# Will this change to a Trainium2 kernel pass its check?

The kernel runs 3 model parts in a row (t5enc, olmod, granited) on the 8 cores of one Trainium2 chip. It is written with Tile and Bass and kept as a source tree under src/, which a build step joins into one file. The check builds it, runs it in the instruction-level simulator with the race detector on, and compares the outputs with a reference. The source before the change passes.

## The change

~~~diff
--- a/src/common/exchange.py
+++ b/src/common/exchange.py
@@ -3,7 +3,6 @@
 from src.common.types import CORES, ENG, GROUPS
 SLOTS = "R p f -> S p R f"
 STACK = "R p f -> S (R p) f"
-SCATTER = "R p (S f) -> S p R f"
 RING = 48
 def halves(t, n, first=0):
     return lambda half: t[first + n * half : first + n * (half + 1)]
@@ -33,10 +32,6 @@
         sem = self._sem()
         inc = self.cc.remote_dma_broadcast_einops(every, mine, remote_sem=sem, repeat=pattern)
         self.cc.wait_inc(sem, inc, acquire=[every])
-    def scatter(self, every, mine, pattern=SCATTER):
-        sem = self._sem()
-        inc = self.cc.remote_dma_broadcast_einops(every, mine, remote_sem=sem, rearrange=pattern)
-        self.cc.wait_inc(sem, inc, acquire=[every])
     def _send(self, arm, sem, targets, rows):
         transfers = []
         for pa, engine, source, target in targets:
@@ -44,13 +39,16 @@
             form = bass.DmaForm("packet", rows=rows)
             transfers.append(bass.RemoteDMATransfer(dma_engine_mask=1 << engine, pieces=[([bass.Src(source)], [to])], forms=[form]))
         self.cc.remote_dma_fused(transfers)
-    def gather_pairs(self, every, source, target, rows=32):
+    def pairs(self, every, source, target, rows=32):
         sem = self._sem()
         for arm in self.tc.SwitchCoreId([ENG.Pool], n=128):
             mine = rank_of(arm)
-            sends = [(pa, e, source(h), target(mine, h)) for pa, engines in peers_of(arm) for h, e in enumerate(engines)]
+            peers = enumerate(peers_of(arm))
+            sends = [(pa, e, source(peer, h), target(mine, h)) for peer, (pa, engines) in peers for h, e in enumerate(engines)]
             self._send(arm, sem, sends, rows)
         self.cc.wait_inc(sem, 2 * CORES, acquire=[every[:]])
+    def gather_pairs(self, every, source, target, rows=32):
+        self.pairs(every, lambda peer, half: source(half), target, rows)
     def to_rank0(self, target, mine, every=None):
         if self.parts == 0:
             self.far = self._sem()
--- a/src/common/handover.py
+++ b/src/common/handover.py
@@ -1,13 +1,19 @@
 import concourse.bass as bass
-from src.common.types import D, I32
+from src.common.types import I32, OWN
 def columns_to_rows(exchange, rows, mine):
     exchange.gather(rows[:], mine[: rows.shape[0], :])
-def halves_to_rows(nc, rows, halves, n):
-    half = D // 2
-    flat = halves[:].rearrange("p r n -> p (r n)")
-    nc.vector.tensor_copy(rows[:n, :half], flat[:n])
-    nc.scalar.copy(rows[:n, half:], flat[64 : 64 + n])
-def copy_own(nc, out, every, width):
-    pid = nc.gpsimd.partition_id()
+def halves_to_columns(nc, ps, halves, n, ident):
+    flat, chunks = halves[:].rearrange("p r n -> p (r n)"), ps.shape[1]
+    for c in range(chunks):
+        for first in (0, 64):
+            rows = slice(first, first + n)
+            nc.tensor.transpose(ps[first : first + 64, c, :], flat[rows, c::chunks], ident[rows, rows])
+def own_of_halves(nc, out, halves, pid):
+    flat, n = halves[:].rearrange("p r n -> p (r n)"), out.shape[0]
+    nc.gpsimd.tensor_copy(out.bitcast(I32), flat[:n, bass.ds((pid % 4) * OWN, OWN)].bitcast(I32))
+def select_half(nc, out, ident, pid):
+    rows, n = out.shape
+    nc.gpsimd.tensor_copy(out, ident[:rows, bass.ds((pid // 4) * 64, n)])
+def copy_own(nc, out, every, width, pid):
     nc.gpsimd.tensor_copy(out.bitcast(I32), every[:, bass.ds(pid * width, width)].bitcast(I32))
 
--- a/src/common/program.py
+++ b/src/common/program.py
@@ -9,6 +9,11 @@
         self.exchange = Exchange(tc)
         self.sems = {}
         self.const = {}
+        self.pid = None
+    def index(self):
+        if self.pid is None:
+            self.pid = self.nc.gpsimd.partition_id()
+        return self.pid
     def sem(self, name):
         if name not in self.sems:
             self.sems[name] = self.tc.alloc_semaphore(name)
--- a/src/granited/config.py
+++ b/src/granited/config.py
@@ -6,7 +6,6 @@
 E = 64
 HID = 512
 KT_PITCH = 130
-ROWS = BATCH + 2 * LAYERS
 EPS = 1e-5
 START, FIRST = 4, 12
 BATCHES = (2, 3, 3, 3, 2, 3, 3, 2, 0, 0, 0, 0)
--- a/src/granited/consts.py
+++ b/src/granited/consts.py
@@ -1,4 +1,5 @@
 from src.common.consts import filled, rotation, rows_to_columns
+from src.common.transpose import columns, transposes
 from src.common.types import BF16, D, F32, P
 from src.granited.config import BATCH, E, EPS, KCH, KT_PITCH, LAYERS
 def build_constants(k):
@@ -44,6 +45,11 @@
     v.tensor_copy(k.rot_q0[0:64], full[0:64])
     k.nc.scalar.copy(k.rot_q1[64:128], full[64:128])
     v.tensor_scalar_mul(k.rot_k[0:64], full[0:64], 8.0)
+def transpose_gains(k):
+    ps = k.ps("mm", [P, KCH, 2 * LAYERS], BF16)
+    transposes(k.nc, ps, columns(k.gain_rows, KCH), k.const["ident"])
+    k.gains = k.sb("gains", [P, KCH, 2 * LAYERS], BF16)
+    k.nc.vector.tensor_copy(k.gains[:], ps[:])
 def gain_tile(k, name, layer):
     t = k.sb("gain_" + name, [P, KCH, BATCH], BF16)
     row = layer + (LAYERS if name == "g_m" else 0)
--- a/src/granited/inputs.py
+++ b/src/granited/inputs.py
@@ -1,6 +1,6 @@
 from src.common.stream import Load, LoadList, by_chunk, by_partition
 from src.common.types import BF16, OWN, P
-from src.granited.config import BATCH, BATCHES, E, HID, KCH, LAYERS, ROWS
+from src.granited.config import BATCHES, E, HID, KCH, LAYERS
 def load_list(k):
     k.w, units = {}, []
     for l in range(LAYERS):
@@ -35,11 +35,10 @@
     t = _tile(k, ("wd", l, a), "wd", [KCH, OWN], 2 * (l % 2) + a)
     return [Load(t, k.ins["w_down"][l].rearrange("(a p c) n -> a p c n", a=2, c=KCH)[a])]
 def load_small(k):
-    k.rows = k.sb("rows", [ROWS, KCH * P], BF16)
+    k.gain_rows = k.sb("gain_rows", [2 * LAYERS, KCH * P], BF16)
     k.angles = k.sb("angles", [1, 2, 32], BF16)
     loads = [Load(k.angles, k.ins[name][:, :], part=k.angles[:, i, :]) for i, name in enumerate(("cos", "sin"))]
     for i, name in enumerate(("g_a", "g_m")):
-        first = BATCH + LAYERS * i
-        loads.append(Load(k.rows, k.ins[name][:, :], part=k.rows[first : first + LAYERS, :]))
+        loads.append(Load(k.gain_rows, k.ins[name][:, :], part=k.gain_rows[LAYERS * i : LAYERS * (i + 1), :]))
     k.stream.small("granited_rows", loads, k.nc.scalar)
 
--- a/src/granited/keys.py
+++ b/src/granited/keys.py
@@ -3,10 +3,10 @@
 from src.common.types import BF16, P
 from src.granited.config import E, KCH
 ALL_BLOCKS = [(t, h) for t in range(2) for h in range(2)]
-def key_blocks(k, kc, blocks):
+def key_blocks(k, kc, blocks, ring="kt"):
     nc, kt = k.nc, k.kt
     copied = ["copied_dve", "copied_act"]
-    banks = [k.ps("kt", [P, 8, P], BF16) for _ in range(min(2, len(blocks)))]
+    banks = [k.ps(ring, [P, 8, P], BF16) for _ in range(min(2, len(blocks)))]
     out = []
     with Pipeline(k, "key_blocks") as pipe:
         pipe.done("turned", kc, k.const["ident"])
--- a/src/granited/plan.py
+++ b/src/granited/plan.py
@@ -9,7 +9,10 @@
     "wv": place(G.at + 2048, 2048),
     "vc": place(G.at + 4096, 8192),
     "wkv": place(M.at + 8192, 4096),
-    "rows": place(M.at + 8192, 4096),
+    "gain_rows": place(M.at + 8192, 4096),
+    "gains": place(H.end - 192, 192),
+    "gain_g_a": place(H.end - 1216, 1024),
+    "own_half": place(H.end - 1280, 64),
     "wgu": places(16384, L.at, F.at, A.at, A.at + 16384),
     "wd": places(8192, F.at + 16384, M.at, C.at, C.at + 8192),
 }
@@ -19,12 +22,12 @@
     [Q.whole, (B.at + 16384, B.end)],
     {
         "kt": 2 * BATCH * KT_PITCH, "rot_q0": 256, "rot_q1": 256, "rot_k": 256, "mask": 64, "ones_d": 256, "eps": 32, "angles": 128,
-        "keep": 256, "swap": 256, "cos_sin": 32, "rot_full": 256, "rep_m": 256, "gains": 192, "xt_in": 1024, "x_own": 512,
-        "angles_wide": 512, "gain_g_a": 1024,
+        "keep": 256, "swap": 256, "cos_sin": 32, "rot_full": 256, "rep_m": 256, "xt_in": 1024, "x_own": 512,
+        "angles_wide": 512,
     },
 )
 PLACES |= pack(
-    [J.whole, S.whole, E.whole, H.whole],
+    [J.whole, S.whole, E.whole, (H.at, H.end - 1280)],
     {
         "ptx": 4352, "gain_g_m": 1024, "xr": (256, 2), "qx": 2112, "xg": 1024, "qkv": 192, "vrep": 256, "p": 512, "vxp": 256,
         "mixn": 128, "hz": 512, "th": 512, "zu": 512, "hid": 256, "last": 128, "mix_send": (256, 2), "x_send": (128, 2),
@@ -35,6 +38,7 @@
 BANKS = {
     "s": (0,),
     "kt": (2, 3),
+    "first": (5, 6),
     "mm": (4, 5, 6),
     "small": (7,),
 }
--- a/src/granited/residual.py
+++ b/src/granited/residual.py
@@ -1,25 +1,24 @@
 from src.common.exchange import halves
-from src.common.handover import copy_own
+from src.common.handover import halves_to_columns, own_of_halves
+from src.common.matmul import accumulate
 from src.common.transpose import columns, transposes
 from src.common.types import ALU, BF16, F32, OWN, P
-from src.granited.config import BATCH, KCH, LAYERS, ROWS
-def transpose_input(k):
-    nc = k.nc
-    ps = k.ps("mm", [P, KCH, ROWS], BF16)
-    transposes(nc, ps, columns(k.rows, KCH), k.const["ident"])
-    k.gains = k.sb("gains", [P, KCH, 2 * LAYERS], BF16)
-    nc.vector.tensor_copy(k.gains[:], ps[:, :, BATCH:ROWS])
+from src.granited.config import BATCH, KCH
+def transpose_input(k, halves):
+    ps = k.ps("mm", [P, KCH, BATCH], BF16)
+    halves_to_columns(k.nc, ps, halves, BATCH, k.const["ident"])
     xt = k.sb("xt_in", [P, KCH, BATCH], BF16)
-    nc.vector.tensor_copy(xt[:], ps[:, :, 0:BATCH])
+    k.nc.vector.tensor_copy(xt[:], ps[:])
     return xt
-def own_slice(k):
-    own = k.sb("x_own", [BATCH, OWN], BF16)
-    copy_own(k.nc, own[:], k.rows[0:BATCH, :], OWN)
+def own_slice(k, halves):
+    own = k.sb("x_own", [64 + BATCH, OWN], BF16)
+    own_of_halves(k.nc, own[:], halves, k.program.index())
     return own
 def transpose_own(k, own):
     nc = k.nc
-    ps = k.ps("mm", [P, 2, BATCH], BF16)
-    transposes(nc, ps, columns(own, 2), k.const["ident"])
+    ps = k.ps("mm", [P, 2, BATCH], F32)
+    for part, cols in enumerate(columns(own, 2)):
+        accumulate(nc, ps[:, part, :], [(cols, k.own_half[:])])
     xr = k.sb("xr", [P, 2, BATCH], F32)
     nc.vector.tensor_copy(xr[:], ps[:])
     return xr
--- a/src/granited/stages.py
+++ b/src/granited/stages.py
@@ -1,7 +1,8 @@
+from src.common.handover import select_half
 from src.common.types import ACT, BF16, CORES, D, P
 from src.granited.attention import new_values, project, rotate, scores, softmax, transpose_weights, weighted_values
 from src.granited.config import BATCH, KCH, LAYERS
-from src.granited.consts import build_constants, build_patterns, build_rotations, gain_tile, zero_backgrounds
+from src.granited.consts import build_constants, build_patterns, build_rotations, gain_tile, transpose_gains, zero_backgrounds
 from src.granited.inputs import load_small
 from src.granited.keys import ALL_BLOCKS, join_kv, key_blocks
 from src.granited.mlp import down, gather_hidden, hidden
@@ -14,6 +15,17 @@
     build_patterns(k)
     zero_backgrounds(k, ("rot_q0", [P]), ("rot_q1", [P]), ("rot_k", [P]))
     build_rotations(k)
+    transpose_gains(k)
+    k.first_gain = gain_tile(k, "g_a", 0)
+    k.own_half = k.sb("own_half", [64 + BATCH, BATCH], BF16)
+    select_half(k.nc, k.own_half[:], k.const["ident"], k.program.index())
+def while_scattered(k):
+    k.first_wkv = join_kv(k, k.w["wk", 0], k.w["wv", 0])
+    key_blocks(k, k.w["kc", 0], ALL_BLOCKS[:2], "first")
+    zero_backgrounds(k, ("qx", [BATCH * 32 + 32]))
+def while_gathered(k):
+    zero_backgrounds(k, ("ptx", [4, 16 * 32 + 32]))
+    key_blocks(k, k.w["kc", 0], ALL_BLOCKS[2:], "first")
 def open_layers(k):
     k.landing = {}
     for name, shape in (("mg", [CORES, 2 * BATCH]), ("xm", [KCH, BATCH]), ("hg", [2, KCH * BATCH]), ("xa", [KCH, BATCH])):
@@ -21,22 +33,18 @@
             k.landing[name, l] = k.sb(name, [P, *shape], BF16)
     k.landing["out", 0] = k.sb("out", [BATCH, D], BF16)
     k.exchange.open(list(k.landing.values()), sends=4 * LAYERS)
-def run(k):
+def run(k, halves):
     w = k.w
     k.nc.scalar.preload_act_table(ACT.Sqrt)
-    zero_backgrounds(k, ("qx", [BATCH * 32 + 32]), ("ptx", [4, 16 * 32 + 32]))
-    own = own_slice(k)
-    xt, xr = transpose_input(k), None
+    xt, xr = transpose_input(k, halves), None
+    own = own_slice(k, halves)
     for l in range(LAYERS):
         if l == LAYERS - 1:
             k.last()
-        gain = gain_tile(k, "g_a", l)
-        wkv = join_kv(k, w["wk", l], w["wv", l]) if l else None
+        gain = gain_tile(k, "g_a", l) if l else k.first_gain
+        wkv = join_kv(k, w["wk", l], w["wv", l]) if l else k.first_wkv
         mg, xm, hg = (k.landing[name, l % 2] for name in ("mg", "xm", "hg"))
         xg, parts = scaled_input(k, xt, gain, BATCH)
-        if l == 0:
-            key_blocks(k, w["kc", 0], ALL_BLOCKS)
-            wkv = join_kv(k, w["wk", 0], w["wv", 0])
         qkv, r = project(k, xg, parts, w["wq", l], wkv)
         rotate(k, qkv, r)
         s = scores(k)
--- a/src/olmod/config.py
+++ b/src/olmod/config.py
@@ -19,7 +19,7 @@
 NT = 4
 NR = NG // NT
 NEG = -(2.0**100)
-WARM_A, WARM_B, WARM_Z, WARM_X = 28, 27, 12, 3
+WARM_A, WARM_B, WARM_Z, WARM_X = 28, 27, 6, 3
 def input_shard_spec():
     cols, own, cache = (None, EVERY), (EVERY,), (None, EVERY, None, None)
     return {
--- a/src/olmod/stages.py
+++ b/src/olmod/stages.py
@@ -82,18 +82,20 @@
     down(k, range(3, FH))
     k.z_mine = k.sb("z_mine", [B, CORES * NL], BF16)
     finish_down(k)
-def finish(k):
-    ex = k.exchange
-    ex.scatter(k.z_all[:], k.z_mine[:])
+def finish(k, while_scattered, while_gathered):
+    ex, n = k.exchange, B // 2
+    part = lambda peer, half: halves(k.z_mine, n)(half)[:, NL * peer : NL * (peer + 1)]
+    ex.pairs(k.z_all, part, lambda rank, half: halves(k.z_all, n)(half)[:, rank, :], rows=n)
     first_residual_rows(k)
     ex.settle(k.ss_mine, k.a_mine, k.b_mine, k.z_mine)
+    while_scattered()
     warm_pe(k, WARM_Z, k.zeros, ring="tp")
     k.d_mine = k.sb("d_mine", [B, ROW], F32)
     packed = sum_partials(k)
-    n = B // 2
     place = lambda rank, half: halves(k.d_all, n, 64 * (rank // 4))(half)[:, rank % 4, :]
     ex.gather_pairs(k.d_all, halves(k.d_mine, n), place, rows=n)
     ex.close()
+    while_gathered()
     second_residual(k)
     return packed
 
--- a/src/schedule.py
+++ b/src/schedule.py
@@ -1,10 +1,10 @@
 from src.common.consts import build_shared
-from src.common.handover import columns_to_rows, halves_to_rows
+from src.common.handover import columns_to_rows
 from src.common.program import Layer, Program
 from src.granited import inputs as granited_inputs
 from src.granited import plan as granited_plan
 from src.granited import stages as granited
-from src.granited.config import BATCH, FIRST, START
+from src.granited.config import FIRST, START
 from src.olmod import consts as olmod_consts
 from src.olmod import inputs as olmod_inputs
 from src.olmod import output as olmod_output
@@ -36,7 +36,7 @@
     olmod.feed_forward(olmo)
     olmo_to_granite(olmo, gran)
     gran.last = lambda: t5enc_output.store_outputs(enc, enc.nc.sync)
-    granited.run(gran)
+    granited.run(gran, olmo.res)
     for layer in (enc, olmo, gran):
         layer.loads.close()
 def encoder_to_olmo(enc, olmo):
@@ -58,9 +58,8 @@
     olmod.alloc_sends(olmo)
     olmo.loads.take(8)
 def olmo_to_granite(olmo, gran):
-    packed = olmod.finish(olmo)
+    packed = olmod.finish(olmo, lambda: granited.while_scattered(gran), lambda: granited.while_gathered(gran))
     gran.loads.take(FIRST - START, behind=packed)
     granited.open_layers(gran)
-    halves_to_rows(gran.nc, gran.rows, olmo.res, BATCH)
     olmod_output.store(olmo, olmo.nc.scalar)
 
--- a/src/t5enc/inputs.py
+++ b/src/t5enc/inputs.py
@@ -62,5 +62,5 @@
     return [Load(k.wd, src[:, a : a + 2, :], part=dst[:, a : a + 2, :]) for a in range(0, CORES, 2)]
 def copy_own_columns(k):
     k.xsl = k.sb("xsl", [P, TT, DC], BF16)
-    copy_own(k.nc, k.xsl[:].rearrange("p t d -> p (t d)"), k.xraw[:].rearrange("p c t d -> p (c t d)"), TT * DC)
+    copy_own(k.nc, k.xsl[:].rearrange("p t d -> p (t d)"), k.xraw[:].rearrange("p c t d -> p (c t d)"), TT * DC, k.program.index())
 
~~~

## Review

The change moves granite preparation into the olmod finish phase and replaces scatter with pair sends. This read is to find out in src/olmod/stages.py which tiles z_all and d_all are and what engine work precedes finish.

~~~text
$ cat -n src/olmod/stages.py | sed -n '1,80p'
1	from src.common.exchange import STACK, halves
2	from src.common.matmul import warm_pe
3	from src.common.types import BF16, CORES, F32, P
4	from src.olmod.attention import (
5	    denominators, keys_transpose, mix_to_rows, open_scores, scores, softmax, transpose_weights, weighted_values,
6	)
7	from src.olmod.config import B, DC, FH, HC, NG, NL, NR, NT, WARM_A, WARM_B, WARM_X, WARM_Z
8	from src.olmod.consts import build_gains, build_rotation
9	from src.olmod.mlp import down, finish_down, gate_up, silu_product, sum_partials, transpose_hidden
10	from src.olmod.oproj import first_residual, first_residual_rows, output_projection, residual_on_pe
11	from src.olmod.output import second_residual
12	from src.olmod.qkv import project_qk, project_v, rotate_qk, row_scales, transpose_x
13	from src.olmod.rows import ROW, ROWS2
14	def alloc_landing(k):
15	    k.xn = k.sb("xn", [B, CORES, NL], BF16)
16	    k.x = k.xn[:].rearrange("b r n -> b (r n)")
17	    k.ss_all = k.sb("ss_all", [CORES, 2 * B], F32)
18	    k.a_all = k.sb("a_all", [B, CORES, NL], BF16)
19	    k.b_all = k.sb("b_all", [B, CORES, ROW], F32)
20	    k.z_all = k.sb("z_all", [B, CORES, NL], BF16)
21	    k.d_all = k.sb("d_all", [ROWS2, 4, ROW], F32)
22	    k.nc.gpsimd.memset(k.d_all[:], 0.0)
23	    k.ss_m = k.sb("ss_m", [ROWS2, 1], F32)
24	    k.nc.gpsimd.memset(k.ss_m[:], 1.0)
25	    k.landing = [k.xn, k.ss_all, k.a_all, k.b_all, k.z_all, k.d_all]
26	    k.v_dram = k.nc.dram_tensor("v_new_rows", [B, NL], BF16)
27	def alloc_sends(k):
28	    k.a_mine, k.b_mine = k.sb("a_mine", [B, NL], BF16), k.sb("b_mine", [B, ROW], F32)
29	    k.hid = [k.sb("hid", [B, HC], BF16) for _ in range(2)]
30	    k.hidt = [k.sb("hidt", [P, FH, B], BF16) for _ in range(2)]
31	    k.junk = [k.sb("junk", [B, P], BF16) for _ in range(2)]
32	def project(k):
33	    transpose_x(k)
34	    project_qk(k)
35	    k.exchange.gather(k.ss_all[:], k.ss_mine[:], STACK)
36	def attend(k):
37	    build_rotation(k)
38	    rotate_qk(k)
39	    kt = {}
40	    for g in range(NG):
41	        kt[g] = keys_transpose(k, g)
42	        if g == 2:
43	            open_scores(k)
44	        if g == NT - 1:
45	            project_v(k)
46	        if g % NT == NT - 1:
47	            k.loads.take()
48	        if g % NT == 0 and g:
49	            scores(k, g // NT - 1, kt)
50	    row_scales(k)
51	    scores(k, NR - 1, kt)
52	    k.loads.take(2)
53	    softmax(k)
54	    transpose_weights(k)
55	    for g in range(NG):
56	        weighted_values(k, g)
57	        if g == 3:
58	            denominators(k)
59	    k.loads.take()
60	    mix_to_rows(k)
61	    k.exchange.gather(k.a_all[:], k.a_mine[:])
62	def feed_forward(k):
63	    ex = k.exchange
64	    build_gains(k)
65	    warm_pe(k, WARM_A, k.zeros, ring="tp")
66	    output_projection(k)
67	    ex.gather(k.b_all[:], k.b_mine[:])
68	    residual_on_pe(k)
69	    warm_pe(k, WARM_B, k.zeros, ring="tp")
70	    warm_pe(k, WARM_X, k.zeros, k.b_all[:].bitcast(BF16)[:, 0, :8], ring="tp")
71	    first_residual(k)
72	    k.nc.scalar.preload_act_table_set("silu_and_others")
73	    gate_up(k, 0, range(DC))
74	    silu_product(k, 0)
75	    gate_up(k, 1, range(DC // 2))
76	    transpose_hidden(k, 0)
77	    gate_up(k, 1, range(DC // 2, DC))
78	    silu_product(k, 1)
79	    k.nc.scalar.preload_act_table_set("natural_log_exp_and_others")
80	    down(k, range(3))
~~~

d_all is zeroed by a gpsimd memset at line 22. Hazards named: granite tiles placed over live olmod tiles, PSUM banks 2, 3, 5 and 6 shared with olmod rings, gpsimd and PE order, the lifetime of res. This call is to find out in src/schedule.py in what order the layers are prepared, run, loaded and handed over, and when granite load batches are taken.

~~~text
$ cat -n src/schedule.py | sed -n '1,70p'
1	from src.common.consts import build_shared
2	from src.common.handover import columns_to_rows, halves_to_rows
3	from src.common.program import Layer, Program
4	from src.granited import inputs as granited_inputs
5	from src.granited import plan as granited_plan
6	from src.granited import stages as granited
7	from src.granited.config import BATCH, FIRST, START
8	from src.olmod import consts as olmod_consts
9	from src.olmod import inputs as olmod_inputs
10	from src.olmod import output as olmod_output
11	from src.olmod import plan as olmod_plan
12	from src.olmod import stages as olmod
13	from src.t5enc import inputs as t5enc_inputs
14	from src.t5enc import output as t5enc_output
15	from src.t5enc import plan as t5enc_plan
16	from src.t5enc import stages as t5enc
17	from src.t5enc.config import DOWN_PARTS
18	def run(tc, stack, ins, outs):
19	    program = Program(tc, stack)
20	    enc = Layer(program, "t5enc", t5enc_plan.PLACES, t5enc_plan.BANKS, ins, outs[0])
21	    olmo = Layer(program, "olmod", olmod_plan.PLACES, olmod_plan.BANKS, ins, outs[1])
22	    gran = Layer(program, "granited", granited_plan.PLACES, granited_plan.BANKS, ins, outs[2])
23	    enc.loads, olmo.loads, gran.loads = t5enc_inputs.load_list(enc), olmod_inputs.load_list(olmo), granited_inputs.load_list(gran)
24	    stack.enter_context(tc.manual_schedule())
25	    build_shared(program)
26	    t5enc.start(enc)
27	    t5enc.open_attention(enc)
28	    t5enc.attend(enc)
29	    t5enc.feed_forward(enc)
30	    encoder_to_olmo(enc, olmo)
31	    olmod.project(olmo)
32	    olmo.loads.until("mlp")
33	    olmod.attend(olmo)
34	    granited.prepare(gran)
35	    gran.loads.take(START)
36	    olmod.feed_forward(olmo)
37	    olmo_to_granite(olmo, gran)
38	    gran.last = lambda: t5enc_output.store_outputs(enc, enc.nc.sync)
39	    granited.run(gran)
40	    for layer in (enc, olmo, gran):
41	        layer.loads.close()
42	def encoder_to_olmo(enc, olmo):
43	    olmod.alloc_landing(olmo)
44	    t5enc_output.open_outputs(enc, olmo.landing)
45	    for n in range(len(DOWN_PARTS)):
46	        t5enc_output.down_part(enc, n)
47	        if n == 0:
48	            columns_to_rows(enc.exchange, olmo.xn, enc.yown[0])
49	            olmo.loads.take(7, behind=enc.down_done[n])
50	        t5enc_output.send_output(enc, n)
51	        if n == 1:
52	            olmod_inputs.load_rows(olmo)
53	            olmod_consts.build_constants(olmo)
54	        if n == 2:
55	            olmo.loads.take(7)
56	            olmod_consts.build_attention_constants(olmo)
57	    enc.nc.scalar.preload_act_table_set("natural_log_exp_and_others")
58	    olmod.alloc_sends(olmo)
59	    olmo.loads.take(8)
60	def olmo_to_granite(olmo, gran):
61	    packed = olmod.finish(olmo)
62	    gran.loads.take(FIRST - START, behind=packed)
63	    granited.open_layers(gran)
64	    halves_to_rows(gran.nc, gran.rows, olmo.res, BATCH)
65	    olmod_output.store(olmo, olmo.nc.scalar)
~~~

This call is to find out where src/granited/plan.py places its tiles and banks: which regions hold gain_rows, gains, kt and qx.

~~~text
$ cat -n src/granited/plan.py | sed -n '1,60p'
1	from src.common.arena import pack, place, places
2	from src.common.spans import A, B, C, D, E, F, G, H, I, J, K, L, M, N, O, Q, S
3	from src.granited.config import BATCH, KT_PITCH
4	PLACES = {
5	    "kc": places(8192, K.at, I.at),
6	    "wq": places(8192, K.at + 8192, D.at),
7	    "wo": places(8192, K.at + 16384, B.at + 8192),
8	    "wk": place(G.at, 2048),
9	    "wv": place(G.at + 2048, 2048),
10	    "vc": place(G.at + 4096, 8192),
11	    "wkv": place(M.at + 8192, 4096),
12	    "rows": place(M.at + 8192, 4096),
13	    "wgu": places(16384, L.at, F.at, A.at, A.at + 16384),
14	    "wd": places(8192, F.at + 16384, M.at, C.at, C.at + 8192),
15	}
16	assert A.end == B.at
17	PLACES |= pack([(N.at, O.end)], {"mg": (1024, 2), "xm": (1024, 2), "hg": (2048, 2), "xa": (1024, 2), "out": 4096})
18	PLACES |= pack(
19	    [Q.whole, (B.at + 16384, B.end)],
20	    {
21	        "kt": 2 * BATCH * KT_PITCH, "rot_q0": 256, "rot_q1": 256, "rot_k": 256, "mask": 64, "ones_d": 256, "eps": 32, "angles": 128,
22	        "keep": 256, "swap": 256, "cos_sin": 32, "rot_full": 256, "rep_m": 256, "gains": 192, "xt_in": 1024, "x_own": 512,
23	        "angles_wide": 512, "gain_g_a": 1024,
24	    },
25	)
26	PLACES |= pack(
27	    [J.whole, S.whole, E.whole, H.whole],
28	    {
29	        "ptx": 4352, "gain_g_m": 1024, "xr": (256, 2), "qx": 2112, "xg": 1024, "qkv": 192, "vrep": 256, "p": 512, "vxp": 256,
30	        "mixn": 128, "hz": 512, "th": 512, "zu": 512, "hid": 256, "last": 128, "mix_send": (256, 2), "x_send": (128, 2),
31	        "h_send": (256, 2), "fin": 512, "diag": (128, 2), "dsum": (32, 2), "hi": (64, 2), "lo": (64, 2), "root": (128, 2),
32	        "rstd": (128, 2), "bias": (32, 2), "sums": (32, 2), "pn": (32, 2), "tot": (32, 2), "rinv": (32, 2), "pr": (32, 2), "hr": (32, 2),
33	    },
34	)
35	BANKS = {
36	    "s": (0,),
37	    "kt": (2, 3),
38	    "mm": (4, 5, 6),
39	    "small": (7,),
40	}
~~~

Granite wkv and gain_rows share M.at+8192, and ptx and qx lie in J, S, E or H. This call is to find out what src/olmod/plan.py places in those regions and which PSUM banks it names.

~~~text
$ cat -n src/olmod/plan.py | sed -n '1,60p'
1	from src.common.arena import pack, place, places
2	from src.common.spans import A, B, C, D, E, F, G, H, I, J, K, L, M, N, O, Q, S
3	from src.olmod.config import NG
4	PAGE = 4096
5	def _pages(span):
6	    return [span.at + PAGE * g for g in range(span.size // PAGE)]
7	_KEYS = _pages(L) + _pages(D) + _pages(F)
8	_VALUES = _pages(G)[:1] + _pages(B) + _pages(G)[1:] + _pages(K)[:4]
9	assert len(_KEYS) == len(_VALUES) == NG
10	PLACES = {
11	    "wqkv": place(K.at, 8192, 3),
12	    "k": places(PAGE, *_KEYS),
13	    "v": places(PAGE, *_VALUES),
14	    "kt": place(A.at, PAGE, 6),
15	    "wo": place(I.at, 8192),
16	    "z_mine": place(I.at + PAGE, PAGE),
17	    "gate": places(8192, _KEYS[0], _KEYS[4], _KEYS[8], K.at + 16384),
18	    "up": places(8192, _KEYS[2], _KEYS[6], _KEYS[10], M.at),
19	    "down": place(A.at, 8192, 3),
20	    "down_f": place(_VALUES[1], PAGE),
21	    "down_q": place(_VALUES[2], 2048, 2),
22	    "x1n": place(_VALUES[3], PAGE),
23	    "res": place(_VALUES[4], 2048),
24	    "sg": place(_VALUES[5], PAGE),
25	    "xn": place(J.at, PAGE),
26	}
27	PLACES |= pack(
28	    [C.whole], {"ss_all": 384, "a_all": 4096, "b_all": 4160, "z_all": 4096, "d_all": 2080, "a_mine": 512, "b_mine": 544, "ss_m": 32}
29	)
30	PLACES |= pack(
31	    [(J.at + PAGE, J.end), Q.whole, H.whole],
32	    {
33	        "zeros": 1024, "ident_f": 512, "ones_f": 512, "row_b": 1536, "row_g": 1024, "kt_new": 3072, "v_new": 3072,
34	        "mask_b": 1280, "qm": 768, "rot": 512, "perm_f": 384, "perm": 192, "mask_a": 64, "eps": 32, "cols": 32,
35	    },
36	)
37	PLACES |= pack(
38	    [O.whole, N.whole, E.whole, S.whole],
39	    {
40	        "xt": 1536, "sq": 384, "ss_mine": 384, "qkg": 768, "vn": 512, "ss_row": 32, "ss_junk": 384, "scales": 32, "mx": 32, "m": 32,
41	        "nb": 32, "sums": 32, "den": 32, "diag_den": 384, "rden": 384, "mixt": 192, "e": 4352, "et": 3264, "mt_all": 1536,
42	        "x1t": 1536, "d_mine": 544, "ss_a": 32, "r_a": 32, "diag": 96, "ss_parts": 32, "hid": (1024, 2), "hidt": (384, 2),
43	        "junk": (256, 2), "gains": 1024,
44	    },
45	)
46	BANKS = {
47	    "tp": (7, 5, 6),
48	    "b": (0, 1, 2, 3, 4),
49	}
~~~

This call is to find out in src/common/arena.py how places are allocated and how a slot is chosen.

~~~text
$ cat -n src/common/arena.py | sed -n '1,80p'
1	import math
2	from dataclasses import dataclass
3	import concourse.bass as bass
4	from src.common.spans import SHARED
5	from src.common.types import P, size_of
6	BANK_BYTES = 2048
7	BANKS = 8
8	@dataclass(frozen=True)
9	class Place:
10	    slots: tuple
11	    size: int
12	def place(at, size, slots=1):
13	    return Place(tuple(at + i * size for i in range(slots)), size)
14	def places(size, *at):
15	    return Place(at, size)
16	def pack(spans, sizes):
17	    spans, out = [list(s) for s in spans], {}
18	    for name, size in sizes.items():
19	        size, slots = size if isinstance(size, tuple) else (size, 1)
20	        size = -(-size // 32) * 32
21	        span = next((s for s in spans if s[1] - s[0] >= size * slots), None)
22	        assert span, f"no room for {name} ({size} x {slots}): {spans}"
23	        out[name] = place(span[0], size, slots)
24	        span[0] += size * slots
25	    return out
26	class Arena:
27	    def __init__(self, tc, stack):
28	        self.sbuf = stack.enter_context(tc.tile_pool(name="arena", bufs=1))
29	        self.psum = stack.enter_context(tc.tile_pool(name="banks", bufs=1, space=bass.MemoryType.PSUM))
30	        self.made = 0
31	    def _label(self, name):
32	        self.made += 1
33	        return f"{name}_{self.made}"
34	    def sbuf_tile(self, name, shape, dtype, at):
35	        label = self._label(name)
36	        return self.sbuf.tile(shape, dtype, name=label, tag=label, offset=at)
37	    def psum_tile(self, name, shape, dtype, bank):
38	        label = self._label(name)
39	        return self.psum.tile(shape, dtype, name=label, tag=label, offset=bank * BANK_BYTES)
40	class Plan:
41	    def __init__(self, prefix, places, banks):
42	        self.prefix, self.places, self.banks, self.turn = prefix, places, banks, {}
43	        for name, p in places.items():
44	            assert all(at % 32 == 0 and 0 <= at and at + p.size <= SHARED.at for at in p.slots), (prefix, name, p)
45	    def take(self, kind, name, slot, n):
46	        if slot is None:
47	            slot = self.turn[kind, name] = (self.turn.get((kind, name), -1) + 1) % n
48	        return slot % n
49	    def sb(self, arena, name, shape, dtype, slot=None, skip=0):
50	        where = self.places[name]
51	        size = math.prod(shape[1:]) * size_of(dtype)
52	        assert shape[0] <= P and skip + size <= where.size, f"{self.prefix}.{name}: {skip} + {size} bytes in {where}"
53	        at = where.slots[self.take("sb", name, slot, len(where.slots))] + skip
54	        return arena.sbuf_tile(f"{self.prefix}_{name}", shape, dtype, at)
55	    def ps(self, arena, name, shape, dtype, slot=None):
56	        ring = self.banks[name]
57	        size = math.prod(shape[1:]) * size_of(dtype)
58	        bank = ring[self.take("ps", name, slot, len(ring))]
59	        assert bank * BANK_BYTES + size <= BANKS * BANK_BYTES, f"{self.prefix}.{name}: bank {bank} + {size} bytes"
60	        return arena.psum_tile(f"{self.prefix}_ps_{name}", shape, dtype, bank)
~~~

This call is to find out the byte offsets of the spans in src/common/spans.py, mainly G, H, I, J, K, M, Q and S.

~~~text
$ cat -n src/common/spans.py | sed -n '1,60p'
1	from dataclasses import dataclass
2	@dataclass(frozen=True)
3	class Span:
4	    at: int
5	    size: int
6	    @property
7	    def end(self):
8	        return self.at + self.size
9	    @property
10	    def whole(self):
11	        return self.at, self.end
12	_NEXT = [0]
13	def _span(size):
14	    at = _NEXT[0]
15	    _NEXT[0] += size
16	    return Span(at, size)
17	A = _span(24576)
18	B = _span(20480)
19	C = _span(16384)
20	D = _span(8192)
21	E = _span(4096)
22	F = _span(24576)
23	G = _span(12288)
24	H = _span(3072)
25	I = _span(8192)
26	J = _span(6144)
27	K = _span(24576)
28	L = _span(16384)
29	M = _span(12288)
30	N = _span(8192)
31	O = _span(6144)
32	Q = _span(10752)
33	S = _span(5984)
34	SHARED = _span(512)
35	SBUF_BYTES = 212832
36	assert _NEXT[0] == SBUF_BYTES, _NEXT
~~~

qx covers S.at to S.at+2112, where olmod packs hid and gains; ptx covers J.at to J.at+4352, where olmod has xn and zeros; banks 5 and 6 lie in olmod ring tp. This call is to find out what finish_down and sum_partials in src/olmod/mlp.py hold around the new while_scattered and while_gathered points.

~~~text
$ cat -n src/olmod/mlp.py | sed -n '1,80p'
1	from src.common.activation import gated
2	from src.common.matmul import side_by_side
3	from src.common.pipeline import Pipeline
4	from src.common.transpose import columns, copier, transposes
5	from src.common.types import ACT, BF16, CORES, F32, P
6	from src.olmod.config import B, DC, FH, HC
7	from src.olmod.rows import column_halves, pack_half
8	def gate_up(k, half, chunks):
9	    if half == chunks[0] == 0:
10	        k.ps_gu = [k.ps("b", [P, HC], F32) for _ in range(2)]
11	    cols = slice(HC * half, HC * (half + 1))
12	    accs = [k.ps_gu[half][row : row + B, :] for row in (0, 64)]
13	    steps = [[(k.x1t[:, c, :], w[c][:, cols]) for w in (k.wg, k.wu)] for c in chunks]
14	    side_by_side(k.nc, accs, steps, start=chunks[0] == 0, stop=chunks[-1] == DC - 1)
15	def silu_product(k, half):
16	    ps = k.ps_gu[half]
17	    gated(k.nc, k.hid[half][:], ps[:B, :], ps[64 : 64 + B, :], ACT.Silu, [k.sg[:, half, :]])
18	def transpose_hidden(k, half):
19	    tp = k.ps("tp", [P, FH, B], BF16)
20	    transposes(k.nc, tp, columns(k.hid[half], FH), k.const["ident"])
21	    copier(k.nc, 1 - half)[1](k.hidt[half][:], tp[:])
22	def down_block(k, half, f, q):
23	    accs = [k.ps_z[n][q][64 * n : 64 * n + B, :] for n in range(2)]
24	    step = [(k.hidt[half][:, f, :], k.wd[half][f][n][q]) for n in range(2)]
25	    return side_by_side(k.nc, accs, [step], start=half == f == 0, stop=half == 1 and f == FH - 1)
26	def down(k, blocks):
27	    if blocks[0] == 0:
28	        k.ps_z = [[k.ps("b", [P, 512], F32) for q in range(2)] for n in range(2)]
29	    for f in blocks:
30	        for q in range(2):
31	            down_block(k, 0, f, q)
32	def finish_down(k):
33	    with Pipeline(k, "finish_down") as pipe:
34	        pipe.done("summed", k.hidt[1], *k.wd_tiles[1])
35	        pipe.done("packed", k.z_mine, *k.ps_z[0], *k.ps_z[1])
36	        for f in range(FH):
37	            for q in range(2):
38	                last = down_block(k, 1, f, q)
39	                if f == FH - 1:
40	                    pipe.signal(last, "summed")
41	        for n in range(2):
42	            engine, copy = copier(k.nc, n)
43	            for q in range(2):
44	                pipe.wait(engine, "summed", q + 1)
45	                at = 1024 * n + 512 * q
46	                pipe.signal(copy(k.z_mine[:, at : at + 512], k.ps_z[n][q][64 * n : 64 * n + B, :]), "packed")
47	def sum_partials(k):
48	    nc = k.nc
49	    tiles, ps = column_halves(k)
50	    with Pipeline(k, "sum_partials") as pipe:
51	        pipe.done("added", k.z_all, k.const["ident"])
52	        pipe.done("sum_packed", k.d_mine, k.gains, *k.junk, *tiles)
53	        parts = [[(k.const["ident"][:B, :B], k.z_all[:, r, P * n : P * (n + 1)]) for n in range(2)] for r in range(CORES)]
54	        pipe.signal(side_by_side(nc, ps, parts), "added")
55	        pipe.wait(nc.scalar, "added")
56	        pipe.wait(nc.vector, "added")
57	        for n in range(2):
58	            if n:
59	                pipe.wait(nc.scalar, "scaled")
60	                pipe.wait(nc.vector, "squared")
61	            square, scale = pack_half(k, n, ps, k.gains[:, 1, :], k.d_mine)
62	            pipe.signal(square, "sum_packed" if n else "squared")
63	            pipe.signal(scale, "sum_packed" if n else "scaled")
64	    return pipe.section
~~~

This call is to find out in src/granited/consts.py which engine writes each constant and what gain_tile reads.

~~~text
$ cat -n src/granited/consts.py | sed -n '1,60p'
1	from src.common.consts import filled, rotation, rows_to_columns
2	from src.common.types import BF16, D, F32, P
3	from src.granited.config import BATCH, E, EPS, KCH, KT_PITCH, LAYERS
4	def build_constants(k):
5	    nc, ident = k.nc, k.const["ident"]
6	    k.mask = k.sb("mask", [P, BATCH], BF16)
7	    for q in range(4):
8	        rows = slice(32 * q, 32 * q + 32)
9	        nc.vector.tensor_copy(k.mask[rows, :], ident[rows, rows])
10	    k.ones_d = filled(k, "ones_d", [P, P], BF16, 1.0 / D)
11	    k.eps = filled(k, "eps", [P, 1], F32, EPS)
12	    k.rep_m = k.sb("rep_m", [P, 4, BATCH], BF16)
13	    nc.vector.tensor_copy(k.rep_m[:], k.mask[:].unsqueeze(1).to_broadcast([P, 4, BATCH]))
14	    k.kt = k.sb("kt", [P, BATCH, KT_PITCH], BF16)
15	def zero_backgrounds(k, *shapes):
16	    for name, shape in shapes:
17	        t = k.sb(name, [P, *shape], BF16)
18	        setattr(k, name, t)
19	        k.nc.scalar.memzero(t[:])
20	def build_patterns(k):
21	    v, ident = k.nc.vector, k.const["ident"]
22	    keep = k.keep = k.sb("keep", [P, 2, E], BF16)
23	    for head in range(2):
24	        rows = slice(64 * head, 64 * head + 64)
25	        v.tensor_copy(keep[rows], ident[rows, rows].unsqueeze(1).to_broadcast([64, 2, E]))
26	    swap = k.swap = filled(k, "swap", [P, 2, 2, 32], BF16, 0.0)
27	    for q in range(4):
28	        rows = slice(32 * q, 32 * q + 32)
29	        v.tensor_copy(swap[rows, :, 1 - q % 2, :], ident[rows, rows].unsqueeze(1).to_broadcast([32, 2, 32]))
30	def build_rotations(k):
31	    v = k.nc.vector
32	    wide = k.sb("angles_wide", [1, 2, 4, 32], BF16)
33	    v.tensor_copy(wide[:], k.angles[:].unsqueeze(2).to_broadcast([1, 2, 4, 32]))
34	    turn = k.ps("small", [P, 2], F32)
35	    rows_to_columns(k.nc, turn, [wide[:, i].rearrange("o q n -> o (q n)") for i in range(2)], k.const["ones"][0:1, 0:1])
36	    cs = k.sb("cos_sin", [P, 2], F32)
37	    v.tensor_scalar_mul(cs[:], turn[:], 0.125)
38	    for q in (1, 3):
39	        rows = slice(32 * q, 32 * q + 32)
40	        v.tensor_scalar_mul(cs[rows, 1:2], cs[rows, 1:2], -1.0)
41	    full = k.sb("rot_full", [P, P], BF16)
42	    swap = k.swap[:].rearrange("p a b c -> p (a b c)")
43	    rotation(k.nc, full[:], k.keep[:].rearrange("p a b -> p (a b)"), [(slice(0, P), swap)], cs[:, 0:1], cs[:, 1:2])
44	    v.tensor_copy(k.rot_q0[0:64], full[0:64])
45	    k.nc.scalar.copy(k.rot_q1[64:128], full[64:128])
46	    v.tensor_scalar_mul(k.rot_k[0:64], full[0:64], 8.0)
47	def gain_tile(k, name, layer):
48	    t = k.sb("gain_" + name, [P, KCH, BATCH], BF16)
49	    row = layer + (LAYERS if name == "g_m" else 0)
50	    k.nc.gpsimd.tensor_copy(t[:], k.gains[:, :, row : row + 1].to_broadcast([P, KCH, BATCH]))
51	    return t
~~~

The lines show sum_partials reading k.gains after while_scattered. By the pack order olmod gains fall at S.at+2048 (after hid, 1024 times 2), and granite qx at S.at with size 2112, so the two would share 64 bytes. This call is to find out the shapes behind this: BATCH, qx, gains and their readers.

~~~text
$ grep -rnE '\bBATCH = |^BATCHES|\bB = |\.gains\b|"gains"|\bqx\b|^LAYERS|"rows"' src
src/olmod/config.py:2:B = 48
src/olmod/mlp.py:52:        pipe.done("sum_packed", k.d_mine, k.gains, *k.junk, *tiles)
src/olmod/mlp.py:61:            square, scale = pack_half(k, n, ps, k.gains[:, 1, :], k.d_mine)
src/olmod/consts.py:16:    k.gains = k.sb("gains", [B, 2, NL], BF16)
src/olmod/consts.py:17:    nc.vector.tensor_copy(k.gains[:], ps[:])
src/olmod/plan.py:43:        "junk": (256, 2), "gains": 1024,
src/olmod/oproj.py:17:        pack_half(k, n, ps, k.gains[:, 0, :], k.b_mine)
src/main.py:6:LAYERS = (("t5enc", spec_t5enc), ("olmod", spec_olmod), ("granited", spec_granited))
src/common/spans.py:18:B = _span(20480)
src/granited/stages.py:27:    zero_backgrounds(k, ("qx", [BATCH * 32 + 32]), ("ptx", [4, 16 * 32 + 32]))
src/granited/config.py:2:LAYERS = 3
src/granited/config.py:3:BATCH = 32
src/granited/config.py:12:BATCHES = (2, 3, 3, 3, 2, 3, 3, 2, 0, 0, 0, 0)
src/granited/inputs.py:38:    k.rows = k.sb("rows", [ROWS, KCH * P], BF16)
src/granited/consts.py:50:    k.nc.gpsimd.tensor_copy(t[:], k.gains[:, :, row : row + 1].to_broadcast([P, KCH, BATCH]))
src/granited/plan.py:12:    "rows": place(M.at + 8192, 4096),
src/granited/plan.py:22:        "keep": 256, "swap": 256, "cos_sin": 32, "rot_full": 256, "rep_m": 256, "gains": 192, "xt_in": 1024, "x_own": 512,
src/granited/plan.py:29:        "ptx": 4352, "gain_g_m": 1024, "xr": (256, 2), "qx": 2112, "xg": 1024, "qkv": 192, "vrep": 256, "p": 512, "vxp": 256,
src/granited/attention.py:31:    blocks = k.qx[:, 0 : 32 * BATCH].rearrange("p (b f) -> p b f", f=32)[:, :, 0:GRP]
src/granited/attention.py:39:        return k.qx[rows, 32 * b - 4 * i : 32 * b - 4 * i + 32], k.kt[rows, b, 0:129]
src/granited/residual.py:10:    k.gains = k.sb("gains", [P, KCH, 2 * LAYERS], BF16)
src/granited/residual.py:11:    nc.vector.tensor_copy(k.gains[:], ps[:, :, BATCH:ROWS])
src/t5enc/norm.py:18:    gp = k.ps("gains", [P, KT], BF16, slot=0)
src/t5enc/norm.py:24:    gp = k.ps("gains", [P, 2, 2], BF16, slot=1)
src/t5enc/plan.py:50:    "gains": (3, 4),
~~~

The shapes show olmod gains as 48 by 2 by 256 BF16, 1024 bytes from S.at+2048, and qx as 1056 BF16, so 2112 bytes from S.at: 64 bytes are shared. This call is to find out in docs/ how manual offsets and overlapping tiles are treated.

~~~text
$ grep -rnE 'offset=|overlap|slot.*(wait|free|release)|out.of.order.*tile|deadlock' docs
(library or docs, not printed)
~~~

The grep pointed to docs/trainium-docs/programming-models/02-tile.md, line 48 for placed tiles and line 206 for the compile stopping on a slot that a later instruction frees. This call is to find out the full rule on a first write over tiles that are still used later.

~~~text
$ cat -n docs/trainium-docs/programming-models/02-tile.md | sed -n '46,70p'
(library or docs, not printed)
~~~

This call is to find out what lines 196 to 210 of the same page say about written order and the compile stop.

~~~text
$ cat -n docs/trainium-docs/programming-models/02-tile.md | sed -n '196,212p'
(library or docs, not printed)
~~~

Line 48 says that a first write waits for the last use of earlier tiles on its bytes, and line 206 that a slot freed later on the same engine stops the compile. The offsets place qx over olmod gains, which sum_partials reads after the qx memzero on nc.scalar. This call is to find out how the changed kernel comes out of the check.

## Verdict

1. The change zeroes granite qx in while_scattered, before sum_partials; before, granited.run did so after olmod.finish (schedule.py 37 to 39).
2. Granite pack (plan.py 26 to 34): J holds 6144 bytes; ptx 4352, gain_g_m 1024 and xr 512 leave 256, so qx (2112) starts at S.at and ends at S.at+2112.
3. Olmod pack (plan.py 37 to 45): hid, 1024 times 2, does not fit O, N or E any more and lies at S.at; gains (1024) follow at S.at+2048. The tiles share 64 bytes.
4. mlp.py 52 and 61: sum_partials still uses gains, and its section waits on nc.scalar (lines 55, 59).
5. zero_backgrounds writes qx with nc.scalar.memzero (consts.py 19). 02-tile.md line 48 makes that write wait for the last use of gains, which lies in a section standing later on the same engine under manual_schedule (schedule.py 24); line 206 says the compile then stops.
6. Closed: ptx overlaps the start of zeros, read earlier by warm_pe; H.end-1280 is H.at+1792, above the 1216 olmod bytes.
7. Open, lighter: PSUM bank 4 in prepare, banks 5 and 6 against ring tp, t5enc tiles, the default engines of manual_schedule. The cycle of step 5 weighs most.

Forecast: deadlock.

## The check

~~~text
tile_stack_t5enc_olmod_granited.py: 49 modules, 2270 lines
E   concourse.bass_interp.DeadlockException: Deadlock detected!
E   Tile granited_qx_576_4664 (needed by I-4665, InstActivation from src/granited/consts.py:20) is waiting for a slot of tag 'granited_qx_576' (without tag= or offset=, a tile's tag is its name) of pool 'arena' (bufs=1); live tiles on the bytes of that tag's free slots: olmod_gains_549_4194.
E   If tiles on the same bytes must be live at the same time, give one of them other bytes, for example with offset= or a larger ring window.
Core 0 deadlocked waiting for tile slot granited_qx_576_4664 (space=SB, bytes=270336, tag=Some("granited_qx_576_arena_95")) in I-4665
(cores stuck: [0]; every core's waits and its program are in check.log)
1 failed
~~~

## Finding the cause

The check ended in the build: the memzero of granited_qx needs bytes that olmod_gains holds, as the offsets gave. This call is to find out whether zeroing qx in while_gathered, after the last use of gains, cures it and what the check then says.

Tile's scheduler stops at the build: the memzero of granited_qx (I-4665, src/granited/consts.py line 20) waits for a slot on bytes that olmod_gains holds. qx lies at S.at to S.at+2112, and gains at S.at+2048 to S.at+3072 (hid takes the first 2048), so 64 bytes are shared. A first write waits for the last use of earlier tiles on its bytes, and gains are last used in sum_partials (src/olmod/mlp.py lines 52 and 61), whose section has nc.scalar work of its own. The change calls zero_backgrounds for qx in while_scattered, which finish in src/olmod/stages.py runs before sum_partials. The nc.scalar write therefore stands ahead of the section that it waits for. Before the change qx was zeroed in run, after finish.

~~~diff
--- a/src/granited/stages.py
+++ b/src/granited/stages.py
@@ -22,9 +22,8 @@
 def while_scattered(k):
     k.first_wkv = join_kv(k, k.w["wk", 0], k.w["wv", 0])
     key_blocks(k, k.w["kc", 0], ALL_BLOCKS[:2], "first")
-    zero_backgrounds(k, ("qx", [BATCH * 32 + 32]))
 def while_gathered(k):
-    zero_backgrounds(k, ("ptx", [4, 16 * 32 + 32]))
+    zero_backgrounds(k, ("qx", [BATCH * 32 + 32]), ("ptx", [4, 16 * 32 + 32]))
     key_blocks(k, k.w["kc", 0], ALL_BLOCKS[2:], "first")
 def open_layers(k):
     k.landing = {}
~~~

The build should order the kernel, because while_gathered stands after sum_partials, the last reader of gains, and the check likely passes. The points left open earlier are the places where another failure would likely appear.

~~~text
tile_stack_t5enc_olmod_granited.py: 49 modules, 2269 lines
Relative error of output 0 in the simulator: 3.908e-03
Relative error of output 1 in the simulator: 6.238e-03
Relative error of output 2 in the simulator: 7.130e-03
1 passed
~~~

The fix was run again with one part left out at a time (lines of the changed kernel):
- src/granited/stages.py:25: needed; without it: E   concourse.bass_interp.DeadlockException: Deadlock detected!
- src/granited/stages.py:27: needed; without it: E   AttributeError: 'common_program__Layer' object has no attribute 'qx'

## Why

The change zeroes granite tile qx in while_scattered (src/granited/stages.py), which finish calls before sum_partials. By the two plan.py files qx ends at S.at+2112 and olmod gains begin at S.at+2048, so 64 bytes are shared. sum_partials in src/olmod/mlp.py still uses gains, and its section has nc.scalar waits, while qx is zeroed by nc.scalar.memzero. Tile's scheduler stopped the build with granited_qx waiting on bytes where olmod_gains was live. With the zeroing moved into while_gathered, after sum_partials, the check passed; without the removal from while_scattered the deadlock came back. No run varies the engine, so the part played by nc.scalar order is not isolated.

In these runs, zeroing qx before sum_partials, the later user of overlapping gains, failed at the build, and zeroing it after sum_partials held.

Read before the verdict: src/olmod/stages.py:1-80, src/schedule.py:1-70, src/granited/plan.py:1-60, src/olmod/plan.py:1-60, src/common/arena.py:1-80, src/common/spans.py:1-60, src/olmod/mlp.py:1-80, src/granited/consts.py:1-60, docs/trainium-docs/programming-models/02-tile.md:46-70, docs/trainium-docs/programming-models/02-tile.md:196-212.
